# Will this change to a Trainium2 kernel pass its check?

The kernel runs 3 model parts in a row (internlm, longf, tinymoe) on the 8 cores of one Trainium2 chip. It is written with Tile and Bass and kept as a source tree under src/, which a build step joins into one file. The check builds it, runs it in the instruction-level simulator with the race detector on, and compares the outputs with a reference. The source before the change passes.

## The change

~~~diff
--- a/src/common/consts.py
+++ b/src/common/consts.py
@@ -19,6 +19,8 @@
         self.owned = area.take("owned", [P, PAD + ROWS + PAD], BF16, "load-out")
         nc.gpsimd.memset(self.ident[:], 1.0)
         keep(nc, self.ident[:], -1, ALU.is_equal, 0, 1, 0.0)
+        nc.gpsimd.memset(self.owned[:], 0.0)
+        self.spread_owners(self.owned[:, PAD : PAD + ROWS])
         nc.gpsimd.memset(self.upto[:], 0.0)
         keep(nc, self.upto[:], -1, ALU.is_ge, 0, 1, MASKED)
         nc.gpsimd.memset(self.half[:], -0.5)
@@ -26,8 +28,6 @@
         keep(nc, self.eighth[:], -1, ALU.is_equal, 0, 1, 0.0)
     def late(self):
         self.nc.gpsimd.memset(self.one[:], 1.0)
-        self.nc.gpsimd.memset(self.owned[:], 0.0)
-        self.spread_owners(self.owned[:, PAD : PAD + ROWS])
         self.nc.gpsimd.memset(self.since[:], 0.0)
         keep(self.nc, self.since[:], 1, ALU.is_ge, 0, -1, MASKED)
     def spread_owners(self, out):
--- a/src/internlm/attention.py
+++ b/src/internlm/attention.py
@@ -24,11 +24,11 @@
 def weigh(k, plan, i):
     begin_weights(k, plan, i)
     end_weights(k, plan, i)
-def flip_weights(k, plan, i):
+def flip_weights(k, plan, i, engines=("dve", "act")):
     count = i + 1
     turned = plan.weightsT.take()
     turns = k.pairs if count == TILES else k.turns
-    for g, engine in enumerate(("dve", "act")):
+    for g, engine in enumerate(engines):
         bank = turns.take("turn", [P, count, P], BF16)
         flip(k.nc, bank, [plan.weighted[i][g][:, j, :] for j in range(count)], k.consts.ident)
         copy(k.nc, engine, turned[:, :count, g, :], bank[:])
--- a/src/internlm/output.py
+++ b/src/internlm/output.py
@@ -12,14 +12,15 @@
     return plan.y_far[:, i * FAR_COLUMNS : (i + 1) * FAR_COLUMNS]
 def own_first(plan):
     return plan.y_far[:, TILES * FAR_COLUMNS :]
-def project_near(k, link, plan, i):
+def project_near(k, plan, i):
     out = project_columns(k, k.outputs, plan, i, plan.w_near, plan.x_near[:, i, :])
     if i == 0:
         copy(k.nc, "act", own_first(plan), out[:])
         return
-    y = plan.y.take()
-    copy(k.nc, "dve", y[:], out[:])
-    link.gather(plan.y_near[i][:], y[:], "R t c -> S t R c")
+    plan.own[i] = plan.y.take()
+    copy(k.nc, "act" if i == TILES - 1 else "dve", plan.own[i][:], out[:])
+def send_near(link, plan, i):
+    link.gather(plan.y_near[i][:], plan.own[i][:], "R t c -> S t R c")
 def project_far(k, plan, i):
     out = project_columns(k, k.far, plan, i, plan.w_far, plan.x_far[:, i, :])
     copy(k.nc, "act", own_far(plan, i), out[:])
--- a/src/internlm/plan.py
+++ b/src/internlm/plan.py
@@ -46,7 +46,7 @@
         self.weightsT = s.ring("weightsT", [P, TILES, QUERIES, P], BF16, 1, "attn1")
         self.small = s.ring("small", [P, 4, QUERIES], F32, 4, "attn1")
         self.mix = s.ring("mix", [P, QUERIES, P], BF16, 3, "attn1")
-        self.scaled, self.flipped, self.projected, self.heads, self.scored, self.weighted = {}, {}, {}, {}, {}, {}
+        self.scaled, self.flipped, self.projected, self.heads, self.scored, self.weighted, self.own = {}, {}, {}, {}, {}, {}, {}
     def angles_of(self, i):
         part = next(n for n, tiles in enumerate(ANGLE_PARTS) if i in tiles)
         return [t[:, i - ANGLE_PARTS[part][0], :] for t in self.angles[part]]
--- a/src/longf/plan.py
+++ b/src/longf/plan.py
@@ -22,12 +22,13 @@
         self.weightsT = s.ring("weights2T", [P, 3, P], BF16, 4, "attn2-crit2")
         self.small = s.ring("small2", [P, 4, HEADS], F32, 4, "attn2-crit2")
         self.v = s.take("v2", [P, TILES, HEADS * HEAD], BF16, "attn2-crit2")
+        self.qk = s.ring("qk2", [P, 2 * HEADS * HEAD], BF16, 2, "attn2-crit2")
         self.qkT = s.take("qk2T", [P, 2, TOKENS], BF16, "attn2-crit2")
         s = k.area(WORK, WORK_END - 1760)
         self.mix = s.take("mix2", [P, TOKENS], BF16, "attn2-ffn2")
         self.mix_all = s.take("mix2_all", [P, CORES, OWN], BF16, "attn2-ffn2")
         self.near_wide = s.ring("near_wide", [NEAR, WIDTH], BF16, 1, "crit2")
-        self.scored, self.weighted, self.flipped = {}, {}, {}
+        self.scored, self.weighted, self.flipped, self.projected = {}, {}, {}, {}
     def _near(self, k):
         s = k.area(LATE, LATE + 24_576)
         self.xT = s.ring("x2T", [P, STEPS, P], BF16, 2, "attn2-crit2")
--- a/src/longf/qkv.py
+++ b/src/longf/qkv.py
@@ -1,13 +1,26 @@
 from src.common.evac import copy
-from src.common.pe import chain
-from src.common.types import F32, P
-from src.longf.config import HEAD, HEADS, ROW_QKV, ROWS, SCALE, STEPS
+from src.common.pe import chain, flip
+from src.common.types import ALU, BF16, F32, P
+from src.longf.config import HEAD, HEADS, QKV, ROW_QKV, ROWS, SCALE, STEPS
 WIDE = HEADS * HEAD
 QUERY, KEY, VALUE = range(3)
 def columns(which):
     return slice(which * WIDE, (which + 1) * WIDE)
-def project(k, plan, j, *parts):
-    out, ones = k.sums.take("qkv2", [P, len(parts), P], F32), k.consts.row(ROW_QKV, ROWS, P)
+def project(k, plan, j):
+    out = k.sums.take("qkv2", [P, QKV], F32)
+    bias = (k.consts.row(ROW_QKV, ROWS, P), plan.rows[:, 0:QKV])
+    chain(k.nc, out[:], [bias, *((plan.flipped[j][:, s, :], plan.w_qkv[:, s, :]) for s in range(STEPS))])
+    plan.projected[j] = plan.qk.take()
+    copy(k.nc, "act", plan.projected[j][:], out[:, : 2 * WIDE])
+    copy(k.nc, "act", plan.v[:, j, :], out[:, columns(VALUE)])
+def flip_heads(k, plan, j):
+    bank = k.flips.take("flip", [P, 2, P], BF16)
+    flip(k.nc, bank, [plan.projected[j][:, columns(n)] for n in (QUERY, KEY)], k.consts.ident)
+    tokens = slice(j * P, (j + 1) * P)
+    k.nc.vector.tensor_single_scalar(plan.qkT[:, QUERY, tokens], bank[:, QUERY, :], SCALE, ALU.mult)
+    copy(k.nc, "dve", plan.qkT[:, KEY, tokens], bank[:, KEY, :])
+def project_flipped(k, plan, j, *parts):
+    out, ones, tokens = k.sums.take("qkv2", [P, len(parts), P], F32), k.consts.row(ROW_QKV, ROWS, P), slice(j * P, (j + 1) * P)
     for n, which in enumerate(parts):
         bias, w = plan.rows[:, columns(which)], plan.w_qkv[:, :, columns(which)]
         steps = [(plan.flipped[j][:, s, :], w[:, s, :]) for s in range(STEPS)]
@@ -17,7 +30,7 @@
         if which == VALUE:
             copy(k.nc, "act", plan.v[:, j, :], out[:, n, :])
         elif which == KEY:
-            copy(k.nc, "dve", plan.qkT[:, KEY, j * P : (j + 1) * P], out[:, n, :])
+            copy(k.nc, "dve", plan.qkT[:, KEY, tokens], out[:, n, :])
         else:
-            k.nc.scalar.mul(plan.qkT[:, QUERY, j * P : (j + 1) * P], out[:, n, :], SCALE)
+            k.nc.scalar.mul(plan.qkT[:, QUERY, tokens], out[:, n, :], SCALE)
 
--- a/src/schedule.py
+++ b/src/schedule.py
@@ -61,9 +61,10 @@
             "weigh": lambda i: attention1.weigh(k, p, i),
             "begin_weights": lambda i: attention1.begin_weights(k, p, i),
             "end_weights": lambda i: attention1.end_weights(k, p, i),
-            "flip_weights": lambda i: attention1.flip_weights(k, p, i),
+            "flip_weights": lambda i, *engines: attention1.flip_weights(k, p, i, engines or ("dve", "act")),
             "mix": lambda i: attention1.mix_values(k, self.link, p, i),
-            "near_out": lambda i: output1.project_near(k, self.link, p, i),
+            "near_out": lambda i: output1.project_near(k, p, i),
+            "send_near": lambda i: output1.send_near(self.link, p, i),
             "far_out": lambda i: output1.project_far(k, p, i),
             "send_far": lambda: output1.send_far(self.link, p),
             "store_near": lambda *tiles: output1.store_near(k, p, tiles),
@@ -116,7 +117,10 @@
             "flip_rows": lambda: params2.flip_rows(k, p),
             "spread_norm": lambda n: own.spread_norm(k, p, n),
             "flip2": lambda j: tokens2.flip_tokens(k, p, self.one, j),
-            "project2": lambda j, *parts: qkv2.project(k, p, j, *parts or (qkv2.KEY, qkv2.QUERY, qkv2.VALUE)),
+            "project2": lambda j: qkv2.project(k, p, j),
+            "flip_heads2": lambda j: qkv2.flip_heads(k, p, j),
+            "keys2": lambda j: qkv2.project_flipped(k, p, j, qkv2.KEY, qkv2.VALUE),
+            "queries2": lambda j: qkv2.project_flipped(k, p, j, qkv2.QUERY),
             "links": lambda n: (near_links, last_links)[n](),
             "load_heads": lambda: self.load(loads2.head_loads(k, p, self.pool_core)),
             "load_biases": lambda: self.load(loads2.bias_loads(k, p, self.core)),
--- a/src/score.py
+++ b/src/score.py
@@ -19,6 +19,10 @@
 begin_weights = step("begin_weights")
 end_weights = step("end_weights")
 near_out = step("near_out")
+send_near = step("send_near")
+flip_heads2 = step("flip_heads2")
+keys2 = step("keys2")
+queries2 = step("queries2")
 far_out = step("far_out")
 send_far = step("send_far")
 store_near = step("store_near")
@@ -69,17 +73,19 @@
     project(2, 3), turn(2), stats(4), late_consts(),
     project(3, 0), flip_heads(2), flip_weights(1), project(3, 1), mix(1), weigh(2), flip(4), project(3, 2), project(3, 3),
     turn(3), flip_weights(2), project(4, 0), flip_heads(3), mix(2), weigh(3), project(4, 1), project(4, 2), project(4, 3),
-    flip_weights(3), turn(4), mix(3), near_out(1), flip_heads(4), begin_weights(4), near_out(2), end_weights(4), wake(20), near_out(3),
+    flip_weights(3), turn(4), mix(3), near_out(1), send_near(1), flip_heads(4), begin_weights(4), near_out(2), send_near(2), end_weights(4),
+    warm(1), near_out(3), send_near(3),
 )
 CROSSING = (
-    links(0), near_consts(), flip2(0), project2(0), mark(1), load_lift(0, 0, after=1), flip2(1), project2(1), flip2(2), project2(2, 1, 2),
+    links(0), near_consts(), flip2(0), project2(0), flip2(1), flip_heads2(0), project2(1), mark(1), load_lift(0, 0, after=1), flip2(2),
+    flip_heads2(1), keys2(2),
 )
 LONGF = (
-    near_attend(0), flip_weights(4), near_attend(1), near(0), mix(4), near_attend(2), near_attend(3),
-    project2(2, 0), flip_rows(), weigh2(0), mark(2), load_lift(0, 1, after=2), load_lift(1, after=2), near_out(4), wake(8),
-    near(1), far_out(3), near(2), far_out(2), near(3), near(4), wake(8), near(5), near(6),
-    flip2(3), project2(3), load_small(), wake(8),
-    near(7), near(8), mark_sent(3), load_lower(0, after=3), load_lift(2), merge_gains(), weigh2(1), far_out(4), far_out(0), near_out(0),
+    near_attend(0), near_attend(1), near(0), flip_weights(4, "act", "act"), warm(1), near_attend(2), near_attend(3), mix(4),
+    queries2(2), flip_rows(), weigh2(0), mark(2), load_lift(0, 1, after=2), load_lift(1, after=2), warm(1),
+    near(1), near_out(4), far_out(3), near(2), send_near(4), near(3), near(4), wake(8), near(5), near(6),
+    flip2(3), project2(3), load_small(), flip_heads2(3), warm(1),
+    near(7), far_out(2), near(8), mark_sent(3), load_lower(0, after=3), load_lift(2), merge_gains(), weigh2(1), far_out(4), far_out(0), near_out(0),
     load_own(),
 )
 TINYMOE = (
~~~

## Review

The change moves the owned fill earlier, adds a ring qk2 beside v2 and qk2T, and reorders the score. This look asks what the link does in src/schedule.py.

~~~text
$ cat -n src/schedule.py | sed -n '1,80p'
1	from contextlib import ExitStack
2	from src import score
3	from src.common.exchange import exchange
4	from src.common.pe import keep_warm
5	from src.common.program import Program
6	from src.common.types import ENGINE, F32, P
7	from src.internlm import attention as attention1
8	from src.internlm import loads as loads1
9	from src.internlm import output as output1
10	from src.internlm import qkv as qkv1
11	from src.internlm import tokens as tokens1
12	from src.internlm.config import STEPS as STEPS1
13	from src.internlm.config import TILES as TILES1
14	from src.internlm.plan import Plan as Plan1
15	from src.longf import attention as attention2
16	from src.longf import loads as loads2
17	from src.longf import near, own
18	from src.longf import params as params2
19	from src.longf import qkv as qkv2
20	from src.longf import tokens as tokens2
21	from src.longf.plan import Plan as Plan2
22	from src.tinymoe import experts as experts3
23	from src.tinymoe import loads as loads3
24	from src.tinymoe import output as output3
25	from src.tinymoe import tokens as tokens3
26	from src.tinymoe.pipeline import Pipeline
27	from src.tinymoe.plan import Plan as Plan3
28	QUARTER = STEPS1 // 4
29	LATER_SENDS = 13
30	class Schedule:
31	    def __init__(self, k):
32	        self.k = k
33	        self.one, self.two, self.three = Plan1(k), Plan2(k), Plan3(k)
34	        self.links = ExitStack()
35	        self.link = self.mark = None
36	        self.steps = self.internlm() | self.longf() | self.tinymoe()
37	    def connect(self, outs, sends, stream=None, spare=0):
38	        self.links.close()
39	        self.link = self.links.enter_context(exchange(self.k.tc, outs, sends, stream, spare))
40	    def play(self, steps):
41	        for step in steps:
42	            self.mark = step.after
43	            self.steps[step.name](*step.numbers)
44	    def load(self, loads):
45	        self.k.stream.load(loads, self.mark)
46	    def begin(self):
47	        self.load(loads1.first_loads(self.k, self.one))
48	        self.core, self.pool_core = self.k.nc.sync.partition_id(), self.k.nc.gpsimd.partition_id()
49	        self.connect([t[:] for t in self.one.mix_all[:-1] + [self.one.y_near[i] for i in (1, 2, 3)]], 2 * TILES1 - 3, spare=LATER_SENDS)
50	    def internlm(self):
51	        k, p = self.k, self.one
52	        return {
53	            "load_w_o": lambda: self.load(loads1.output_loads(k, p, self.pool_core)),
54	            "stats": lambda i: tokens1.statistics(k, p, i, self.pool_core),
55	            "flip": lambda i: tokens1.flip_tokens(k, p, i),
56	            "spread_gain": lambda: tokens1.spread_gain(k, p),
57	            "scale": lambda i: tokens1.scale_tokens(k, p, i),
58	            "project": lambda i, q: qkv1.project(k, p, i, range(q * QUARTER, (q + 1) * QUARTER)),
59	            "turn": lambda i: qkv1.turn_heads(k, p, i),
60	            "flip_heads": lambda i: qkv1.flip_heads(k, p, i),
61	            "weigh": lambda i: attention1.weigh(k, p, i),
62	            "begin_weights": lambda i: attention1.begin_weights(k, p, i),
63	            "end_weights": lambda i: attention1.end_weights(k, p, i),
64	            "flip_weights": lambda i: attention1.flip_weights(k, p, i),
65	            "mix": lambda i: attention1.mix_values(k, self.link, p, i),
66	            "near_out": lambda i: output1.project_near(k, self.link, p, i),
67	            "far_out": lambda i: output1.project_far(k, p, i),
68	            "send_far": lambda: output1.send_far(self.link, p),
69	            "store_near": lambda *tiles: output1.store_near(k, p, tiles),
70	            "store_far": lambda: output1.store_far(k, self.link, p),
71	        }
72	    def longf(self):
73	        k, p = self.k, self.two
74	        def near_links():
75	            arrivals = (p.near_mix_all, p.near_parts, p.near_out_rows, self.one.mix_all[-1], self.one.y_near[4])
76	            self.connect([t[:] for t in arrivals], 5, "near")
77	        def last_links():
78	            arrivals = (p.mix_all, p.midT_all, *p.parts, self.three.parts, self.three.y_all)
79	            self.connect([*(t[:] for t in arrivals), self.one.far[:, :, :]], 8, "last")
80	        group = attention2.near_group()
~~~

The first half of src/schedule.py holds the constructor and the first steps. This look asks what the longf steps and the marks in its second half do.

~~~text
$ cat -n src/schedule.py | sed -n '81,160p'
81	        tile = attention2.tile_group
82	        near_steps = (
83	            lambda: near.begin_projection(k, p, self.one),
84	            lambda: near.end_projection(k, p),
85	            lambda: near.norm_mid(k, p),
86	            lambda: near.flip_mid(k, p),
87	            lambda: near.lift(k, p),
88	            lambda: near.begin_lower(k, p),
89	            lambda: near.lower(k, self.link, p),
90	            lambda: near.sum_parts(k, p),
91	            lambda: near.norm_sums(k, self.link, p),
92	        )
93	        near_attention = (
94	            lambda: attention2.score_heads(k, p, group),
95	            lambda: attention2.soften(k, p, group),
96	            lambda: attention2.flip_weights(k, p, group),
97	            lambda: (attention2.mix_values(k, p, group, p.near_mix[:]), attention2.gather_near(self.link, p)),
98	        )
99	        own_steps = (
100	            lambda: attention2.scatter_own(self.link, p),
101	            lambda: own.project(k, p),
102	            lambda: own.gather_mid(k, self.link, p),
103	            lambda: own.scatter_parts(self.link, p, 0),
104	            lambda: own.scatter_parts(self.link, p, 1),
105	            lambda: own.finish(k, p),
106	            lambda: own.send(self.link, p),
107	        )
108	        return {
109	            "mark": lambda n: k.marks.pass_by(k.nc.tensor, n),
110	            "mark_sent": lambda n: k.marks.pass_by(k.nc.gpsimd, n),
111	            "hold_sends": lambda n: k.marks.hold_sends(n),
112	            "late_consts": lambda: k.consts.late(),
113	            "wake": lambda n: keep_warm(k.nc, k.flips.take("warm", [P, P], F32)[:], k.consts.ident[:], n),
114	            "warm": lambda n, bank=0: keep_warm(k.nc, k.arena.psum("warm", [P, 512], F32, bank)[:], p.w_o[:, 0, 0:512], 2 * n),
115	            "near_consts": lambda: near.constants(k, p),
116	            "flip_rows": lambda: params2.flip_rows(k, p),
117	            "spread_norm": lambda n: own.spread_norm(k, p, n),
118	            "flip2": lambda j: tokens2.flip_tokens(k, p, self.one, j),
119	            "project2": lambda j, *parts: qkv2.project(k, p, j, *parts or (qkv2.KEY, qkv2.QUERY, qkv2.VALUE)),
120	            "links": lambda n: (near_links, last_links)[n](),
121	            "load_heads": lambda: self.load(loads2.head_loads(k, p, self.pool_core)),
122	            "load_biases": lambda: self.load(loads2.bias_loads(k, p, self.core)),
123	            "load_rows": lambda: self.load(loads2.row_loads(k, p)),
124	            "load_own": lambda: loads2.load_own_rows(k, p, self.one),
125	            "weigh2": lambda j: attention2.weigh(k, p, tile(j)),
126	            "flip_weights2": lambda j: attention2.flip_weights(k, p, tile(j)),
127	            "mix2": lambda j: attention2.mix_values(k, p, tile(j), attention2.owned(p, j)),
128	            "near_attend": lambda n: near_attention[n](),
129	            "near": lambda n: near_steps[n](),
130	            "own": lambda n: own_steps[n](),
131	            "own_lift": lambda f: own.lift(k, p, f),
132	            "own_lower": lambda j: [own.lower(k, p, j, h) for h in range(2)],
133	        }
134	    def tinymoe(self):
135	        k, p = self.k, self.three
136	        sums, hidden = {}, {}
137	        def lift(x, *quarters):
138	            for quarter in quarters or range(4):
139	                experts3.lift(k, p, x, quarter, sums.setdefault(x, []))
140	        def gate(x):
141	            hidden[x] = experts3.gate(k, p, x, sums[x])
142	        pipeline = Pipeline(k.tc)
143	        def step(x):
144	            hidden[x] = pipeline.step(k, p, x, hidden[x - 1], self.sums)
145	        def lower(x):
146	            if x == 0:
147	                self.sums = experts3.output_banks(k)
148	            experts3.lower(k, p, x, hidden[x], self.sums)
149	        last_steps = (
150	            lambda: (output3.partial(k, p, self.sums), output3.scatter(self.link, p)),
151	            lambda: output3.finish(k, self.link, p, self.two.near_owners[:]),
152	            lambda: self.link.collect(
153	                [self.two.landed, p.landed],
154	                lambda: (own.store_output(k, self.two), output3.store(k, p)),
155	                ENGINE.SP,
156	                ENGINE.Activation,
157	            ),
158	        )
159	        return {
160	            "load_small": lambda: self.load(loads3.small_loads(k, p)),
~~~

warm takes PSUM bank 0 and reads w_o, while wake took a bank of k.flips. This look asks which banks src/common/program.py hands out.

~~~text
$ cat -n src/common/program.py | sed -n '1,80p'
1	from src.common.arena import END, SMALL, Area, Arena, Banks
2	from src.common.consts import Consts
3	from src.common.order import Marks
4	from src.common.stream import Stream
5	CONSTANTS_END = SMALL + 1312
6	class Program:
7	    def __init__(self, tc, ins, outs, stack):
8	        self.tc, self.nc, self.ins, self.outs = tc, tc.nc, ins, outs
9	        self.arena = Arena(tc, stack)
10	        self.consts = Consts(self.nc, Area(self.arena, SMALL, CONSTANTS_END))
11	        self.marks = Marks(tc)
12	        self.stream = Stream(tc, self.marks)
13	        self.flips = Banks(self.arena, [0, 1])
14	        self.spread = Banks(self.arena, [2, 3, 4, 5])
15	        self.pairs = Banks(self.arena, [2, 3])
16	        self.wide = Banks(self.arena, [2, 3, 4, 5], width=2)
17	        self.turns = Banks(self.arena, [5, 4])
18	        self.mixes = Banks(self.arena, [5])
19	        self.heads = Banks(self.arena, [6, 7])
20	        self.outputs = Banks(self.arena, [7])
21	        self.far = Banks(self.arena, [6, 7])
22	        self.near = Banks(self.arena, [2, 3])
23	        self.scores = Banks(self.arena, [4, 5, 0, 1, 4, 5, 4, 5, 4, 5])
24	        self.sums = Banks(self.arena, [6, 7])
25	        self.lifts = Banks(self.arena, [2, 3, 4, 5])
26	        self.lone = Banks(self.arena, [0])
27	        self.own = Banks(self.arena, [0, 4, 5])
28	    def area(self, start=CONSTANTS_END, end=END):
29	        return Area(self.arena, start, end)
~~~

pairs and near share banks 2 and 3, and near(0) now precedes flip_weights(4); bank 0 serves flips, scores and warm. This look asks what src/longf/near.py holds between near(0) and near(1).

~~~text
$ cat -n src/longf/near.py | sed -n '1,80p'
1	from src.common import rows
2	from src.common.consts import MASKED, keep
3	from src.common.evac import copy
4	from src.common.norms import row_stats, scale_and_shift, standardize
5	from src.common.pe import chain, cut, flip
6	from src.common.types import ALU, BF16, F32, FN, P
7	from src.longf.config import EPS, HALF, HIDDEN_STEPS, NEAR, NEAR_OWN, ROW_DOWN, ROW_O, ROWS, STEPS, WIDTH, WINDOW, WORKERS
8	from src.longf.params import norm_of
9	from src.longf.tokens import rows_of
10	HALVES = (slice(0, HALF), slice(HALF, WIDTH))
11	def constants(k, plan):
12	    nc = k.nc
13	    for n, pick in enumerate(plan.picks):
14	        nc.gpsimd.memset(pick[:], 1.0)
15	        keep(nc, pick[:], -2, ALU.is_equal, n * P - 1, 1, 0.0)
16	    nc.gpsimd.memset(plan.near_mask[:], 0.0)
17	    keep(nc, plan.near_mask[:], 1, ALU.is_ge, WINDOW - 1, -2, MASKED)
18	    keep(nc, plan.near_mask[:], -1, ALU.is_ge, WINDOW + 1, 2, MASKED)
19	    k.consts.spread_owners(plan.near_owners[:])
20	def half_tiles(k, name, count=NEAR):
21	    return [k.near.take(name, [count, HALF], F32) for _ in range(2)]
22	def wide_chain(k, out, pairs, start, stop, halves=(0, 1)):
23	    for h in halves:
24	        chain(k.nc, out[h][:], [(lhsT, rhs[:, HALVES[h]]) for lhsT, rhs in pairs], start=start, stop=stop)
25	def begin_projection(k, plan, before):
26	    out = plan.near_out = half_tiles(k, "near_out")
27	    bias = (k.consts.row(ROW_O, ROWS, NEAR), plan.rows[:])
28	    wide_chain(k, out, [bias, *((pick[:], rows_of(before, n)) for n, pick in enumerate(plan.picks))], True, False)
29	def end_projection(k, plan):
30	    wide_chain(k, plan.near_out, [(plan.near_mix_all[:, r, :], plan.w_o[:, r, :]) for r in range(WORKERS)], False, True)
31	def norm_rows(k, plan, out, sums):
32	    count, halves = out.shape[0], [t[:] for t in sums]
33	    scratch = plan.scratch.take()[:count]
34	    row_stats(k.nc, scratch[:, 12:14], halves, scratch[:, 0:12])
35	    standardize(k.nc, [out[:, half] for half in HALVES], halves, scratch[:, 12:14], EPS, scratch[:, 14:17], k.consts.half[:count, :])
36	def norm_mid(k, plan):
37	    plan.near_mid = plan.near_wide.take()
38	    norm_rows(k, plan, plan.near_mid[:], plan.near_out)
39	def flip_mid(k, plan):
40	    for h, engine in enumerate(("act", "dve")):
41	        bank = k.flips.take("flip", [P, STEPS // 2, NEAR], BF16)
42	        flip(k.nc, bank, cut(plan.near_mid[:, HALVES[h]]), k.consts.ident)
43	        for n in range(STEPS // 2):
44	            s = h * STEPS // 2 + n
45	            gain, bias = norm_of(plan, "a", s)
46	            scale_and_shift(k.nc, engine, plan.near_midT[:, s, :], bank[:, n, :], gain, bias)
47	def lift(k, plan):
48	    bank = k.sums.take("near_hidden", [P, HIDDEN_STEPS, NEAR], F32)
49	    ones = k.consts.ident[0:HIDDEN_STEPS, 0:HIDDEN_STEPS].unsqueeze(2).to_broadcast([HIDDEN_STEPS, HIDDEN_STEPS, NEAR])
50	    k.nc.tensor.matmul(bank[:], lhsT=plan.b_up[:], rhs=ones, start=True, stop=False)
51	    for f in range(HIDDEN_STEPS):
52	        pairs = [(plan.w_up[:, s, f * P : (f + 1) * P], plan.near_midT[:, s, :]) for s in range(STEPS)]
53	        chain(k.nc, bank[:, f, :], pairs, start=False, stop=f == HIDDEN_STEPS - 1)
54	    k.nc.scalar.activation(plan.near_hidden[:], bank[:], FN.Gelu_apprx_tanh)
55	def begin_lower(k, plan):
56	    out = plan.near_down = half_tiles(k, "near_down")
57	    wide_chain(k, out, [(k.consts.row(ROW_DOWN, ROWS, NEAR, k.consts.eighth), plan.rows[:])], True, False)
58	    for s in range(STEPS):
59	        h, n = divmod(s, STEPS // 2)
60	        chain(k.nc, out[h][:, n * P : (n + 1) * P], [(plan.near_midT[:, s, :], k.consts.eighth[:])], start=False, stop=False)
61	def lower(k, link, plan):
62	    pairs = [(plan.near_hidden[:, f, :], plan.w_down[:, f, :]) for f in range(HIDDEN_STEPS)]
63	    part = plan.near_wide.take()
64	    for h, engine in enumerate(("act", "dve")):
65	        wide_chain(k, plan.near_down, pairs, False, True, [h])
66	        copy(k.nc, engine, part[:, HALVES[h]], plan.near_down[h][:])
67	    rows.scatter(link, plan.near_parts[:], part[:])
68	def sum_parts(k, plan):
69	    plan.near_sums = half_tiles(k, "near_sum", NEAR_OWN)
70	    wide_chain(k, plan.near_sums, [(plan.near_owners[:], plan.near_parts[:])], True, True)
71	def norm_sums(k, link, plan):
72	    norm_rows(k, plan, plan.near_rows[:], plan.near_sums)
73	    rows.gather(link, plan.near_out_rows[:], plan.near_rows[:])
~~~

This look asks which engines and tiles src/internlm/attention.py uses in flip_weights and mix_values, and which banks they hold.

~~~text
$ cat -n src/internlm/attention.py | sed -n '1,60p'
1	from src.common.evac import copy
2	from src.common.pe import chain, flip
3	from src.common.softmax import exponents, normalize
4	from src.common.types import BF16, F32, P
5	from src.internlm.config import HEAD, QUERIES, SCALE, TILES
6	BANK_TILES = 4
7	def score(k, plan, i, g):
8	    ring = k.pairs if i < BANK_TILES else k.wide
9	    out = ring.take("score", [P, i + 1, P], F32)
10	    query, keys = plan.qkT[:, i, g, :], plan.qkT[:, :, QUERIES, :]
11	    for first in range(0, i + 1, BANK_TILES):
12	        last = min(first + BANK_TILES, i + 1)
13	        k.nc.tensor.matmul(out[:, first:last, :], lhsT=query, rhs=keys[:, first:last, :], start=True, stop=last <= i)
14	    chain(k.nc, out[:, i, :], [(k.consts.ident[:], k.consts.upto[:])], start=False)
15	    return out
16	def begin_weights(k, plan, i):
17	    scores = [score(k, plan, i, g)[:].rearrange("t j r -> t (j r)") for g in range(QUERIES)]
18	    tiles = plan.weighted[i] = [plan.weights.take() for _ in range(QUERIES)]
19	    flat = [t[:].rearrange("t j r -> t (j r)")[:, : (i + 1) * P] for t in tiles]
20	    plan.scored[i] = flat, plan.small.take()[:]
21	    exponents(k.nc, flat, scores, SCALE, plan.scored[i][1])
22	def end_weights(k, plan, i):
23	    normalize(k.nc, *plan.scored[i])
24	def weigh(k, plan, i):
25	    begin_weights(k, plan, i)
26	    end_weights(k, plan, i)
27	def flip_weights(k, plan, i):
28	    count = i + 1
29	    turned = plan.weightsT.take()
30	    turns = k.pairs if count == TILES else k.turns
31	    for g, engine in enumerate(("dve", "act")):
32	        bank = turns.take("turn", [P, count, P], BF16)
33	        flip(k.nc, bank, [plan.weighted[i][g][:, j, :] for j in range(count)], k.consts.ident)
34	        copy(k.nc, engine, turned[:, :count, g, :], bank[:])
35	    plan.weighted[i] = turned
36	def mix_values(k, link, plan, i):
37	    out = (k.sums if i == TILES - 1 else k.mixes).take("mix", [HEAD, QUERIES, P], F32)
38	    chain(k.nc, out[:], [(plan.v[:, j, :], plan.weighted[i][:, j]) for j in range(i + 1)])
39	    mix = plan.mix.take()
40	    copy(k.nc, "act", mix[:], out[:])
41	    link.gather(plan.mix_all[i][:], mix[:], "R e g t -> S e R g t")
~~~

near(0) starts sums in near_out on banks 2 and 3 with stop False and near(1) ends them; flip_weights(4) now takes the same banks between. This look asks what the pages in docs say on a tile slot whose owner is used after a later tile took it.

~~~text
$ grep -rnE 'deadlock|overlap|release|offset=|still (in use|live)' docs
(library or docs, not printed)
~~~

The docs grep pointed to 02-tile.md lines 29 to 54, which let offset tiles overlap and make a first write wait for the last use of earlier tiles on its bytes. This look asks what happens to an old tile used after that.

~~~text
$ cat -n docs/trainium-docs/programming-models/02-tile.md | sed -n '25,100p'
(library or docs, not printed)
~~~

02-tile.md line 48 makes a first write wait for the last use of earlier tiles on its bytes; lines there do not show whether the scheduler may reorder the tensor engine. This look asks which scheduling mode or priority src selects.

~~~text
$ grep -rnE 'schedule|priority|TileContext|tile_critical|no_dep|fence|manual' src
src/tinymoe/pipeline.py:21:        with k.tc.tile_critical(name=f"expert_{x}", done=done):
src/main.py:2:from src.schedule import run
src/schedule.py:175:    with tc.manual_schedule():
src/common/stream.py:19:            with self.tc.tile_critical(name=f"load_{self.count}", done={(sem, 16): [load.tile] for sem, load in group}):
src/common/order.py:10:        with self.tc.tile_critical(name=f"hold_{n}", done={}):
~~~

~~~text
$ grep -rnE 'manual_schedule|program order|Deadlock detected' docs/trainium-docs/programming-models/02-tile.md
(library or docs, not printed)
~~~

src/schedule.py line 175 opens manual_schedule; with no engines= given, 02-tile.md lines 184 and 206 keep every engine in written order inside the region and stop the compile if an instruction needs a slot that is freed only by a later one of its own engine. This look asks whether all sections are inside it.

~~~text
$ cat -n src/schedule.py | sed -n '158,195p'
158	        )
159	        return {
160	            "load_small": lambda: self.load(loads3.small_loads(k, p)),
161	            "load_lift": lambda x, *which: self.load(loads3.lift_loads(k, p, x, which or (0, 1))),
162	            "load_lower": lambda x: self.load(loads3.lower_loads(k, p, x)),
163	            "merge_gains": lambda: tokens3.merge_gains(k, p, self.two),
164	            "flip3": lambda: tokens3.flip_tokens(k, p, self.two),
165	            "keep3": lambda: tokens3.keep_tokens(k, p, self.two),
166	            "scales": lambda: tokens3.scales(k, p),
167	            "factors": lambda: tokens3.factors(k, p),
168	            "lift": lift,
169	            "gate": gate,
170	            "lower": lower,
171	            "expert": step,
172	            "finish": lambda n: last_steps[n](),
173	        }
174	def run(tc, ins, outs, stack):
175	    with tc.manual_schedule():
176	        s = Schedule(Program(tc, ins, outs, stack))
177	        s.begin()
178	        for steps in (score.INTERNLM, score.CROSSING, score.LONGF, score.TINYMOE):
179	            s.play(steps)
180	        s.links.close()
~~~

flip_weights takes pairs just when its count equals TILES of src/internlm/config.py. This look asks for TILES there and for the constants in longf.

~~~text
$ grep -rnE '^(TILES|BANK_TILES|HEAD|HEADS|QUERIES|QKV|TOKENS|NEAR|NEAR_TILES|NEAR_COLUMNS|FAR_COLUMNS|P|PAD|ROWS|STEPS|WORKERS|CORES).*=' src
src/tinymoe/config.py:1:TOKENS = 96
src/tinymoe/config.py:6:STEPS = WIDTH // 128
src/tinymoe/plan.py:6:PLACES = (
src/tinymoe/loads.py:3:PIECES = 2
src/internlm/config.py:1:TOKENS = 640
src/internlm/config.py:3:TILES = TOKENS // 128
src/internlm/config.py:6:HEAD = 128
src/internlm/config.py:7:QUERIES = 2
src/internlm/config.py:8:STEPS = WIDTH // 128
src/internlm/config.py:10:QKV = (QUERIES + 2) * HEAD
src/internlm/config.py:15:NEAR_COLUMNS = READ // 8
src/internlm/config.py:16:FAR_COLUMNS = (WIDTH - READ) // 8
src/internlm/config.py:17:PACK = TILES * FAR_COLUMNS + NEAR_COLUMNS
src/internlm/attention.py:6:BANK_TILES = 4
src/common/arena.py:8:PHASES = ("load", "attn1", "proj1", "attn2", "crit2", "ffn2", "moe", "moe2", "out")
src/common/consts.py:3:ROWS = P // CORES
src/common/consts.py:4:TILES = 4
src/common/consts.py:5:PAD = (TILES - 1) * ROWS
src/common/memory.py:6:PARTS = Y_ALL + 8192
src/common/types.py:8:P = 128
src/common/types.py:9:CORES = 8
src/longf/config.py:1:TOKENS = 512
src/longf/config.py:3:TILES = TOKENS // 128
src/longf/config.py:4:HEAD = 64
src/longf/config.py:5:HEADS = 2
src/longf/config.py:6:WORKERS = 6
src/longf/config.py:7:STEPS = WIDTH // 128
src/longf/config.py:8:QKV = 3 * HEADS * HEAD
src/longf/config.py:12:ROWS_A_TILE = OWN // TILES
src/longf/config.py:18:NEAR = 96
src/longf/config.py:19:NEAR_TILES = 3
src/longf/config.py:20:NEAR_OWN = NEAR // 8
src/longf/config.py:23:ROWS = ROW_NORMS + len(NORMS)
src/longf/loads.py:7:HEAD_COLUMNS = HEADS * HEAD
~~~

This look asks which banks and tiles src/longf/attention.py uses in near attention.

~~~text
$ cat -n src/longf/attention.py | sed -n '1,75p'
1	from dataclasses import dataclass
2	from src.common.evac import copy
3	from src.common.pe import chain, flip
4	from src.common.softmax import softmax
5	from src.common.types import BF16, CORES, F32, P
6	from src.longf.config import HEAD, HEADS, NEAR, NEAR_TILES, TILES
7	@dataclass(frozen=True)
8	class Group:
9	    queries: slice
10	    count: int
11	    keys: range
12	def near_group():
13	    return Group(slice(1, 2 * NEAR, 2), NEAR, range(NEAR_TILES))
14	def tile_group(j):
15	    return Group(slice(j * P, (j + 1) * P), P, range(max(0, j - 1), min(TILES, j + 2)))
16	def masks(k, plan, group):
17	    if group.count == NEAR:
18	        return [(0, plan.near_mask)]
19	    own = group.queries.start // P
20	    return [(n * P, k.consts.since if key < own else k.consts.upto) for n, key in enumerate(group.keys) if key != own]
21	def score(k, plan, group, h):
22	    width = len(group.keys) * P
23	    out = k.scores.take("score2", [group.count, width], F32)
24	    mine = slice(h * HEAD, (h + 1) * HEAD)
25	    keys = plan.qkT[mine, 1, group.keys[0] * P : (group.keys[-1] + 1) * P]
26	    for n, (at, mask) in enumerate(masks(k, plan, group)):
27	        lhsT = k.consts.ident[: group.count, : group.count]
28	        k.nc.tensor.matmul(out[:, at : at + mask.shape[-1]], lhsT=lhsT, rhs=mask[:], start=n == 0, stop=False, skip_group_check=True)
29	    k.nc.tensor.matmul(out[:], lhsT=plan.qkT[mine, 0, group.queries], rhs=keys, start=False, stop=True, skip_group_check=True)
30	    return out
31	def score_heads(k, plan, group):
32	    plan.scored[group] = [score(k, plan, group, h)[:] for h in range(HEADS)]
33	def soften(k, plan, group):
34	    tiles = plan.weighted[group] = [plan.weights.take() for _ in range(HEADS)]
35	    flat = [t[: group.count].rearrange("t j r -> t (j r)")[:, : len(group.keys) * P] for t in tiles]
36	    softmax(k.nc, flat, plan.scored[group], 1.0, plan.small.take()[: group.count])
37	def weigh(k, plan, group):
38	    score_heads(k, plan, group)
39	    soften(k, plan, group)
40	def flip_weights(k, plan, group):
41	    turned = []
42	    for h, engine in enumerate(("dve", "act")):
43	        bank = k.flips.take("flip", [P, len(group.keys), group.count], BF16)
44	        weights = plan.weighted[group][h]
45	        flip(k.nc, bank, [weights[: group.count, n, :] for n in range(len(group.keys))], k.consts.ident)
46	        turned.append(plan.weightsT.take())
47	        copy(k.nc, engine, turned[h][:, : len(group.keys), : group.count], bank[:])
48	    plan.weighted[group] = turned
49	def mix_values(k, plan, group, out):
50	    sums = k.sums.take("mix2", [P, group.count], F32)
51	    for h in range(HEADS):
52	        turned = plan.weighted[group][h]
53	        pairs = [(plan.v[:, key, h * HEAD : (h + 1) * HEAD], turned[:, n, : group.count]) for n, key in enumerate(group.keys)]
54	        chain(k.nc, sums[h * HEAD : (h + 1) * HEAD, :], pairs)
55	    copy(k.nc, "act", out, sums[:] if group.count == NEAR else sums[:].rearrange("e (s t) -> e s t", s=CORES))
56	def owned(plan, j):
57	    return plan.mix[:].rearrange("e (s j t) -> e s j t", s=CORES, j=TILES)[:, :, j, :]
58	def gather_near(link, plan):
59	    link.gather(plan.near_mix_all[:], plan.near_mix[:], "R e t -> S e R t")
60	def scatter_own(link, plan):
61	    link.scatter(plan.mix_all[:], plan.mix[:], "R e (S t) -> S e R t")
~~~

All four sections lie inside manual_schedule (src/schedule.py 175 to 179), and longf has near queries from tiles 0 and 1. The remaining question is whether the check stops on banks 2 and 3, where flip_weights(4) now falls between near(0) and near(1).

## Verdict

1. The change moves near(0) ahead of flip_weights(4); the old order was flip_weights(4), near_attend(1), near(0).
2. src/longf/near.py lines 20 to 30 and src/common/program.py line 22: near(0) opens near_out in PSUM banks 2 and 3 with stop False, near(1) ends those sums on the tensor engine, and near(2) reads them (line 38).
3. src/internlm/attention.py lines 28 to 34: with i = 4, count is 5, which is TILES (640 // 128), so both turn tiles come from k.pairs, banks 2 and 3 (program.py line 15). Before, their copies were written ahead of near(0), so the banks were free in turn.
4. Now the first transpose into bank 2 must wait for the last use of near_out, by the overlap rule in 02-tile.md line 48. That last use is the read in near(2), which follows the matmuls of near(1), written later on the same tensor engine.
5. src/schedule.py lines 175 to 179 put all sections in manual_schedule, so the engine cannot reorder; 02-tile.md line 206 names a compile stop where only a later instruction of the same engine frees the needed slot, which likely covers this case, as the freeing read lies behind such matmuls. This weighs most and fires.
6. Closed: near_attend needs query tiles 0 and 1 and key tiles 0 to 2 (src/longf/attention.py lines 12 to 13), all written before it.
7. Open, weighed lower: the data waits of the loads after the marks, the reordered near-link sends, and the earlier owned fill.

Forecast: deadlock.

## The check

~~~text
tile_stack_internlm_longf_tinymoe.py: 40 modules, 1550 lines
E   concourse.bass_interp.DeadlockException: Deadlock detected!
E   Tile turn_236_1211 (needed by I-1212, InstMatmult from src/common/pe.py:10) is waiting for a slot of tag 'turn_236' (without tag= or offset=, a tile's tag is its name) of pool 'banks' (bufs=1); live tiles on the bytes of that tag's free slots: near_out_233_1202.
E   If tiles on the same bytes must be live at the same time, give one of them other bytes, for example with offset= or a larger ring window.
Core 0 deadlocked waiting for tile slot turn_236_1211 (space=PSUM, bytes=262144, tag=Some("turn_236_banks_100")) in I-1212
(cores stuck: [0]; every core's waits and its program are in check.log)
1 failed
~~~

## Finding the cause

The message names near_out as the live tile on the bank that a turn tile wants, at pe.py line 10. The cure would put near(0) behind flip_weights(4). This look asks how the LONGF lines of the changed src/score.py read.

~~~text
$ cat -n src/score.py | sed -n '66,100p'
66	load_lower = step("load_lower")
67	INTERNLM = (
68	    spread_gain(), wake(20), scale(0), flip(0), stats(0), load_biases(), load_rows(),
69	    project(0, 0), project(0, 1), scale(1), flip(1), stats(1), scale(2), project(0, 2), project(0, 3), turn(0), load_w_o(), stats(2),
70	    load_heads(), project(1, 0), project(1, 1), flip(2), project(1, 2), scale(3), flip_heads(0), weigh(0), project(1, 3),
71	    turn(1), stats(3),
72	    project(2, 0), project(2, 1), flip_heads(1), flip_weights(0), flip(3), weigh(1), mix(0), project(2, 2), scale(4),
73	    project(2, 3), turn(2), stats(4), late_consts(),
74	    project(3, 0), flip_heads(2), flip_weights(1), project(3, 1), mix(1), weigh(2), flip(4), project(3, 2), project(3, 3),
75	    turn(3), flip_weights(2), project(4, 0), flip_heads(3), mix(2), weigh(3), project(4, 1), project(4, 2), project(4, 3),
76	    flip_weights(3), turn(4), mix(3), near_out(1), send_near(1), flip_heads(4), begin_weights(4), near_out(2), send_near(2), end_weights(4),
77	    warm(1), near_out(3), send_near(3),
78	)
79	CROSSING = (
80	    links(0), near_consts(), flip2(0), project2(0), flip2(1), flip_heads2(0), project2(1), mark(1), load_lift(0, 0, after=1), flip2(2),
81	    flip_heads2(1), keys2(2),
82	)
83	LONGF = (
84	    near_attend(0), near_attend(1), near(0), flip_weights(4, "act", "act"), warm(1), near_attend(2), near_attend(3), mix(4),
85	    queries2(2), flip_rows(), weigh2(0), mark(2), load_lift(0, 1, after=2), load_lift(1, after=2), warm(1),
86	    near(1), near_out(4), far_out(3), near(2), send_near(4), near(3), near(4), wake(8), near(5), near(6),
87	    flip2(3), project2(3), load_small(), flip_heads2(3), warm(1),
88	    near(7), far_out(2), near(8), mark_sent(3), load_lower(0, after=3), load_lift(2), merge_gains(), weigh2(1), far_out(4), far_out(0), near_out(0),
89	    load_own(),
90	)
91	TINYMOE = (
92	    flip3(), keep3(), far_out(1), links(1), lift(0, 0), flip_weights2(0), mix2(0), weigh2(2), flip_weights2(1), lift(0, 1), mix2(1),
93	    flip_weights2(2), weigh2(3), lift(0, 2), mix2(2), lift(0, 3), flip_weights2(3), mix2(3), own(0), load_lower(1), load_lift(3),
94	    load_lower(2), lift(1, 0), scales(), send_far(), lift(1, 1), lift(1, 2), factors(), gate(0), lift(1, 3), gate(1),
95	    spread_norm(0), spread_norm(1), lower(0), lift(2, 0), lift(2, 1), own(1), lift(2, 2), lift(2, 3), own(2), mark_sent(6),
96	    load_lift(4, after=6), load_lower(3), load_lower(4), gate(2), lower(1), expert(3), own_lift(0), own_lift(1), own_lift(2),
97	    own_lower(0), own_lower(1), own(3), own_lower(2), own_lower(3), own(4),
98	    store_near(1, 2, 3, 4), store_far(), expert(4), own(5), lower(4), finish(0), own(6), finish(1), finish(2),
99	)
~~~

Line 84 of the changed src/score.py has near(0) ahead of flip_weights(4), as the message implies. The remaining question is whether the build gets past banks 2 and 3, and whether the run then passes, once those two steps are exchanged.

The message says that tile turn_236, needed by a transpose at src/common/pe.py line 10, waits for bytes held by near_out_233. src/score.py line 84 runs near(0) before flip_weights(4). near(0) takes both near_out halves from k.near, banks 2 and 3, and starts sums that near(1) ends at line 86 and near(2) reads. flip_weights(4) has count 5, equal to TILES, so it takes its turn tiles from k.pairs, also banks 2 and 3. Its first transpose therefore waits for near_out's last use, which lies behind later matmuls of the same tensor engine, and manual_schedule (src/schedule.py, line 175 before the change) keeps the written order. The change's new first line of LONGF set it off; before, flip_weights(4) came ahead of near(0).

~~~diff
--- a/src/score.py
+++ b/src/score.py
@@ -81,7 +81,7 @@
     flip_heads2(1), keys2(2),
 )
 LONGF = (
-    near_attend(0), near_attend(1), near(0), flip_weights(4, "act", "act"), warm(1), near_attend(2), near_attend(3), mix(4),
+    near_attend(0), near_attend(1), flip_weights(4, "act", "act"), near(0), warm(1), near_attend(2), near_attend(3), mix(4),
     queries2(2), flip_rows(), weigh2(0), mark(2), load_lift(0, 1, after=2), load_lift(1, after=2), warm(1),
     near(1), near_out(4), far_out(3), near(2), send_near(4), near(3), near(4), wake(8), near(5), near(6),
     flip2(3), project2(3), load_small(), flip_heads2(3), warm(1),
~~~

The build likely gets past the slot wait, because the turn tiles have been copied out by the act engine before near(0) takes banks 2 and 3. The check likely passes, as the other moved steps keep their producers ahead of their readers.

~~~text
tile_stack_internlm_longf_tinymoe.py: 40 modules, 1550 lines
Relative error of output 0 in the simulator: 3.708e-03
Relative error of output 1 in the simulator: 6.815e-03
Relative error of output 2 in the simulator: 7.680e-03
1 passed
~~~

## Why

In src/score.py the change put near(0) ahead of flip_weights(4). near(0) takes both near_out halves from k.near, PSUM banks 2 and 3, and opens sums there that matmuls of near(1), written after flip_weights(4) on the same tensor engine, end and near(2) then reads. flip_weights(4) has count 5, equal to TILES, so its turn tiles come from k.pairs, also banks 2 and 3. With all sections inside manual_schedule, the build deadlocked: turn_236, needed at src/common/pe.py line 10, waited for bytes on which near_out_233 was live. Exchanging these two steps alone, with the rest of the change kept, gave a pass; no run varied manual_schedule.

In these versions flip_weights(4) ahead of near(0) held, with near_attend(1) between them or before both, while flip_weights(4) between near(0) and near(1) deadlocked at the build.

Read before the verdict: src/schedule.py:1-80, src/schedule.py:81-160, src/common/program.py:1-80, src/longf/near.py:1-80, src/internlm/attention.py:1-60, docs/trainium-docs/programming-models/02-tile.md:25-100, src/schedule.py:158-195, src/longf/attention.py:1-75.
